# Will this change to a Trainium2 kernel pass its check?

The kernel runs 3 model parts in a row (aimv2, helium, llama1b) on the 8 cores of one Trainium2 chip. It is written with Tile and Bass and kept as a source tree under src/, which a build step joins into one file. The check builds it, runs it in the instruction-level simulator with the race detector on, and compares the outputs with a reference. The source before the change passes.

## The change

~~~diff
--- a/src/common/arena.py
+++ b/src/common/arena.py
@@ -25,7 +25,7 @@
 HELIUM = SimpleNamespace(
     norm=(1, 0), raw=((6, 7), (6, 7), (4, 5)), swapped=(4, 5, 7), scores=((6, 7), (6, 7), (4, 5)), weights=(0, 1), project=(2, 5), halves=(7, 6),
 )
-LLAMA1B = SimpleNamespace(chain=3, qkv=2, past=2, values=2, keys=(6, 4, 5, 2))
+LLAMA1B = SimpleNamespace(chain=3, qkv=2, past=2, values=2, keys=(6, 4, 6, 2))
 class Arena:
     def __init__(self, nc, stack):
         self.nc = nc
--- a/src/helium/loads.py
+++ b/src/helium/loads.py
@@ -12,7 +12,10 @@
     return [(raw, raw[:], k.ins[name][:, :].rearrange("(p t) c -> p t c", p=P)) for raw, name in ((b.cosn, "helium_cos"), (b.sinn, "helium_sin"))]
 def load_front(k, b, after):
     low, high = rows(k, b, 0), rows(k, b, 1)
-    k.stream.load("load_helium", [*angles(k, b), low[0], high[0], *low[1:], *high[1:]], after=after)
+    k.stream.load("load_helium", [low[0], high[0], low[1]], after=after)
+def load_rest(k, b, after):
+    low, high = rows(k, b, 0), rows(k, b, 1)
+    k.stream.load("load_helium_r", [low[2], *high[1:], *angles(k, b)], after=after)
 def load_back(k, b, after):
     src = k.ins["helium_w_o"][:, :].rearrange("(k p) c -> p k c", p=P)
     k.stream.load("load_helium_o", pieces(b.wo, b.wo[:], src, 8), after=after)
--- a/src/schedule.py
+++ b/src/schedule.py
@@ -69,20 +69,18 @@
         (queries, a, 0, 1), (scores, a, 0), (exponents, a, 2),
         (warm, 4, 2), (divide, a, 1), (weights, a, 1), (exponents, a, 3), (warm, 5, 2), (copy, a, 1, dve), (mix, a, 1), (send_mix, a, 1),
         (divide, a, 2), (weights, a, 2), (warm, 6, 1), (copy, a, 2, act), (exponents, a, 0), (mix, a, 2), (send_mix, a, 2),
-        (divide, a, 3), (weights, a, 3), (warm, 5, 2), (copy, a, 3, dve), (mix, a, 3), (send_mix, a, 3),
+        (divide, a, 3), (weights, a, 3), (warm, 5, 2), (copy, a, 3, dve), (mix, a, 3),
         (divide, a, 0), gain(dve, a.wg, range(1)), (warm, 4, 1),
-        (project, a, 1), (send_x1, a, 1), (weights, a, 0), (copy, a, 0, act), gain(dve, a.wg, range(1, 5)), (gains.turn, 4, 2), (mix, a, 0),
-        (project, a, 2), (send_x1, a, 2), gain(dve, a.wg, range(5, 8)), gain(act, a.wu, range(2)),
-        (project, a, 3), (send_x1, a, 3), (send_mix, a, 0), (h_loads.load_front, b, [a.x1s[3]]), gain(act, a.wu, range(2, 4)), (warm, 7, 1),
+        (project, a, 1), (send_x1, a, 1), (send_mix, a, 3), (weights, a, 0), (copy, a, 0, act), gain(dve, a.wg, range(1, 5)), (gains.turn, 4, 2), (mix, a, 0),
+        (project, a, 2), (send_x1, a, 2), (h_loads.load_front, b, [a.x1s[2]]), gain(dve, a.wg, range(5, 8)), gain(act, a.wu, range(4)), (warm, 7, 2),
         (sq, a, 1, dve), gain(dve, a.wu, range(4, 8)),
-        (up, a, 1, 0, range(4)), (sums, a, 1), (roots, a, 1), (up, a, 1, 0, range(4, 8)), (halve, a, 1), (activate, a, 1), (up, a, 1, 1), (multiply, a, 1), (warm, 7, 1),
-        (turn, a, 1), (down, a, 1, dve, act), (send_down, a, 1),
-        (sq, a, 2, dve), (up, a, 2, 0), (h_weights.twice, b), (sums, a, 2), (roots, a, 2), scale(dve, 0, 0, range(4)), (halve, a, 2), (activate, a, 2),
-        (up, a, 2, 1), (sq, a, 3, act), scale(dve, 0, 0, range(4, 8)), (multiply, a, 2), (h_weights.angles, b, (4, 5)), (warm, 2, 3), (turn, a, 2),
-        scale(act, 1, 0, range(4)), scale(dve, 0, 1, range(8)), (warm, 2, 2),
-        (a_fold.run, a, 1), (a_fold.send, a, 1), (project, a, 0), scale(act, 1, 0, range(4, 8)), (down, a, 2, act, act),
-        (send_down, a, 2), (h_weights.add_up, b, 0), (up, a, 3, 0), (sums, a, 3), (roots, a, 3), scale(dve, 1, 1, range(8)),
-        (h_weights.add_up, b, 1), (halve, a, 3), (activate, a, 3), (up, a, 3, 1), (send_x1, a, 0), (multiply, a, 3), (warm, 7, 1),
+        (up, a, 1, 0, range(4)), (sums, a, 1), (roots, a, 1), (up, a, 1, 0, range(4, 8)), (halve, a, 1), (activate, a, 1), (up, a, 1, 1), (multiply, a, 1),
+        (project, a, 3), (turn, a, 1), scale(dve, 0, 0, range(4)), (down, a, 1, dve, act), (send_down, a, 1), (h_loads.load_rest, b, [a.dns[1]]),
+        (sq, a, 2, dve), (up, a, 2, 0), scale(act, 1, 0, range(5)), (sums, a, 2), (roots, a, 2), scale(dve, 0, 0, range(4, 8)), (halve, a, 2), (activate, a, 2),
+        (up, a, 2, 1), (multiply, a, 2), (turn, a, 2), scale(act, 1, 0, range(5, 8)), (h_weights.twice, b), (warm, 2, 3),
+        (a_fold.run, a, 1), (a_fold.send, a, 1), (send_x1, a, 3), (send_mix, a, 0), (h_loads.load_back, b, [a.ys[1]]),
+        (h_weights.add_up, b, 0), scale(dve, 0, 1, range(8)), (h_weights.angles, b, (4, 5)), (down, a, 2, act, act), (send_down, a, 2),
+        scale(dve, 1, 1, range(8)), (h_weights.add_up, b, 1), (warm, 7, 2),
     ]
 def helium(k, a, b, c):
     act, dve = k.act, k.dve
@@ -92,29 +90,28 @@
     swap, values, table, rotate = h_qkv.swap, h_qkv.values, h_norm.table, h_qkv.rotate
     mix = lambda t, h: [(h_att.mix, b, t, h), (h_att.send, b, t, h)]
     return [
-        (sq, a, b, 0, act), (h_loads.load_back, b, [a.zR[0]]), (l_loads.load_queries, c, [a.zR[0]]),
+        (sq, a, b, 0, act), (l_loads.load_queries, c, [a.ys[1]]),
         (products, a, b, 0, 0), (rounded, b, 0, 0), (sums, b, 0), (roots, b, 0), (products, a, b, 0, 1), (swap, b, 0, 0),
         (products, a, b, 0, 2), (rounded, b, 0, 1), (rotate, b, 0, 0), (swap, b, 0, 1), (values, b, 0), (spread, b, 0), (table, b, 0), (rotate, b, 0, 1),
-        (warm, 4, 3),
-        (scores, b, 0, 0), (scores, b, 0, 1), (exponents, b, 0, 0), (exponents, b, 0, 1), (warm, 5, 5),
-        (divide, b, 0, 0), (divide, b, 0, 1), (weights, b, 0, 0, dve), (weights, b, 0, 1, act), (warm, 5, 1), *mix(0, 0), *mix(0, 1), (fold, a, 2), (send_z, a, 2), (turn, a, 3),
-        (down, a, 3, dve, act), (a_up.squares, a, 0, act), (up, a, 0, 0), (a_up.sums, a, 0), (a_up.roots, a, 0), (a_up.halve, a, 0), (a_up.activate, a, 0),
-        (up, a, 0, 1), (send_down, a, 3), (a_up.multiply, a, 0), (a_fold.all_rows, a, 1, act, 3),
-        (h_project.run, a, b, 0), (l_loads.load_front, c, [b.mixb[0]]), (l_enter.send, b, c),
+        (a_project.run, a, 0), (a_up.squares, a, 3, act), (warm, 5, 1),
+        (scores, b, 0, 0), (scores, b, 0, 1), (exponents, b, 0, 0), (exponents, b, 0, 1), (up, a, 3, 0),
+        (divide, b, 0, 0), (divide, b, 0, 1), (weights, b, 0, 0, dve), (weights, b, 0, 1, act), (a_up.sums, a, 3), (a_up.roots, a, 3), *mix(0, 0), *mix(0, 1), (fold, a, 2), (send_z, a, 2),
+        (a_up.halve, a, 3), (a_up.activate, a, 3), (up, a, 3, 1), (a_project.send, a, 0), (a_up.multiply, a, 3), (turn, a, 3), (down, a, 3, dve, act), (send_down, a, 3),
+        (h_project.run, a, b, 0), (l_loads.load_front, c, [b.mixb[0]]), (l_enter.send, b, c), (a_fold.all_rows, a, 1, act, 3), (l_qkv.tables, c),
         (sq, a, b, 1, dve), (products, a, b, 1, 0), (rounded, b, 1, 0), (sums, b, 1), (roots, b, 1),
         (products, a, b, 1, 1), (swap, b, 1, 0), (products, a, b, 1, 2), (rounded, b, 1, 1), (rotate, b, 1, 0), (swap, b, 1, 1), (values, b, 1),
         (spread, b, 1), (table, b, 1), (rotate, b, 1, 1), (fold, a, 3), (send_z, a, 3),
-        (scores, b, 1, 0), (scores, b, 1, 1), (turn, a, 0), (l_qkv.tables, c),
+        (scores, b, 1, 0), (scores, b, 1, 1),
         (exponents, b, 1, 0), (exponents, b, 1, 1), (l_enter.turn, c), (l_enter.gain, c),
-        (l_loads.load_cache, c, "k", [0, 1], [c.xR]), (l_loads.load_cache, c, "v", [0, 1], [c.xR]), (l_loads.load_back, c, [c.xR]),
+        (l_loads.load_cache, c, "k", [0, 1], [c.xR, a.ys[3]]), (l_loads.load_cache, c, "v", [0, 1], [c.xR]), (l_loads.load_back, c, [c.xR]),
         (l_qkv.products, c, 0), (l_enter.sums, c), (l_enter.roots, c), (l_qkv.scale_tables, c), (divide, b, 1, 0), (divide, b, 1, 1),
-        (l_qkv.products, c, 1), (l_qkv.rotate, c), (weights, b, 1, 0, act), (weights, b, 1, 1, act), *mix(1, 0), *mix(1, 1), keys[0], keys[1],
+        (l_qkv.products, c, 1), (a_up.squares, a, 0, act), (l_qkv.rotate, c), (weights, b, 1, 0, act), (weights, b, 1, 1, act), (up, a, 0, 0), (a_up.sums, a, 0), *mix(1, 0), *mix(1, 1), (a_up.roots, a, 0), (a_up.halve, a, 0), (a_up.activate, a, 0), (up, a, 0, 1), (a_up.multiply, a, 0), keys[0], keys[1],
         (l_scores.spread, c), keys[2], keys[3], (sq, a, b, 2, dve), (products, a, b, 2, 0), (l_scores.scores, c), (rounded, b, 2, 0), (products, a, b, 2, 1), (sums, b, 2), (roots, b, 2), (l_scores.exponents, c),
         (swap, b, 2, 0), (products, a, b, 2, 2), (rounded, b, 2, 1), (rotate, b, 2, 0), (values, b, 2), (spread, b, 2), (swap, b, 2, 1), (table, b, 2), (l_scores.divide, c),
         (rotate, b, 2, 1),
         (h_project.send, b, 0), (outputs.store_y0, a, 1), (outputs.store_y1, b, 0), (l_mix.turn, c), (scores, b, 2, 0), (scores, b, 2, 1), (exponents, b, 2, 0), (exponents, b, 2, 1),
         (l_mix.values, c), (l_mix.lift, c), (l_mix.send, c), (divide, b, 2, 0), (weights, b, 2, 0, act), (divide, b, 2, 1), *mix(2, 0), (weights, b, 2, 1, dve), *mix(2, 1),
-        (down, a, 0, act, act), (send_down, a, 0), (a_fold.all_rows, a, 2, dve, 1),
+        (turn, a, 0), (down, a, 0, act, act), (send_down, a, 0), (a_fold.all_rows, a, 2, dve, 1),
         (h_project.run, a, b, 1), (h_project.send, b, 1), (outputs.store_y0, a, 2), (h_project.run_first, a, b, 2),
         (l_project.run, b, c), (outputs.send_y2, c), (h_project.run_second, b, 2), (h_project.run_half, b, 2, 0), (h_project.send_half, b, 0), (h_project.run_half, b, 2, 1), (h_project.send_half, b, 1),
         (fold, a, 0), (a_fold.rows, a, 0), (a_fold.send_rows, a, 0),
~~~

## Review

The diff reorders src/schedule.py, splits load_front in src/helium/loads.py and moves one LLAMA1B keys bank from 5 to 6 in src/common/arena.py. Which orders did the schedule hold before the change around both hunks, and what precedes and follows the moved entries?

~~~text
$ cat -n src/schedule.py | sed -n '50,129p'
50	        (warm, 7, 6), (turn, a, 0), (copy, a, 0, dve), (squares, a, 0), (warm, 7, 1), CUT,
51	        (gains.turn, 7, 1), (warm, 7, 1), CUT,
52	        (turn, a, 1), (copy, a, 1, dve), (squares, a, 1), (turn, a, 2), (copy, a, 2, dve), (squares, a, 2), (warm, 7, 1),
53	        (turn, a, 3), (copy, a, 3, dve), (squares, a, 3), (warm, 7, 4), (a_norm.roots, a),
54	    ]
55	def aimv2(k, a, b, c):
56	    act, dve = k.act, k.dve
57	    scores, exponents, copy, mix, send_mix = a_att.scores, a_att.exponents, a_att.copy, a_att.mix, a_att.send
58	    divide, weights = a_att.divide, a_att.weights
59	    project, send_x1 = a_project.run, a_project.send
60	    gain = lambda lane, w, tiles: (a_up.gains, a, lane, w, tiles)
61	    scale = lambda lane, half, part, tiles: (h_weights.scale, b, lane, half, part, tiles)
62	    sq, up, sums, roots = a_up.squares, a_up.products, a_up.sums, a_up.roots
63	    halve, activate, multiply, turn, down, send_down = a_up.halve, a_up.activate, a_up.multiply, a_up.turn, a_down.run, a_down.send
64	    queries, keys, values = a_qkv.copy_queries, a_qkv.copy_keys, a_qkv.copy_values
65	    return [
66	        (a_qkv.gains_qk, a), (a_qkv.gains_v, a), (a_norm.diagonals, a), (a_qkv.products_qk, a),
67	        (a_qkv.products_v, a, range(6)), (queries, a, 1, 1), (keys, a), (queries, a, 2, 2),
68	        (scores, a, 1), (a_qkv.products_v, a, (6, 7)), (scores, a, 2), (scores, a, 3), (exponents, a, 1), (values, a),
69	        (queries, a, 0, 1), (scores, a, 0), (exponents, a, 2),
70	        (warm, 4, 2), (divide, a, 1), (weights, a, 1), (exponents, a, 3), (warm, 5, 2), (copy, a, 1, dve), (mix, a, 1), (send_mix, a, 1),
71	        (divide, a, 2), (weights, a, 2), (warm, 6, 1), (copy, a, 2, act), (exponents, a, 0), (mix, a, 2), (send_mix, a, 2),
72	        (divide, a, 3), (weights, a, 3), (warm, 5, 2), (copy, a, 3, dve), (mix, a, 3), (send_mix, a, 3),
73	        (divide, a, 0), gain(dve, a.wg, range(1)), (warm, 4, 1),
74	        (project, a, 1), (send_x1, a, 1), (weights, a, 0), (copy, a, 0, act), gain(dve, a.wg, range(1, 5)), (gains.turn, 4, 2), (mix, a, 0),
75	        (project, a, 2), (send_x1, a, 2), gain(dve, a.wg, range(5, 8)), gain(act, a.wu, range(2)),
76	        (project, a, 3), (send_x1, a, 3), (send_mix, a, 0), (h_loads.load_front, b, [a.x1s[3]]), gain(act, a.wu, range(2, 4)), (warm, 7, 1),
77	        (sq, a, 1, dve), gain(dve, a.wu, range(4, 8)),
78	        (up, a, 1, 0, range(4)), (sums, a, 1), (roots, a, 1), (up, a, 1, 0, range(4, 8)), (halve, a, 1), (activate, a, 1), (up, a, 1, 1), (multiply, a, 1), (warm, 7, 1),
79	        (turn, a, 1), (down, a, 1, dve, act), (send_down, a, 1),
80	        (sq, a, 2, dve), (up, a, 2, 0), (h_weights.twice, b), (sums, a, 2), (roots, a, 2), scale(dve, 0, 0, range(4)), (halve, a, 2), (activate, a, 2),
81	        (up, a, 2, 1), (sq, a, 3, act), scale(dve, 0, 0, range(4, 8)), (multiply, a, 2), (h_weights.angles, b, (4, 5)), (warm, 2, 3), (turn, a, 2),
82	        scale(act, 1, 0, range(4)), scale(dve, 0, 1, range(8)), (warm, 2, 2),
83	        (a_fold.run, a, 1), (a_fold.send, a, 1), (project, a, 0), scale(act, 1, 0, range(4, 8)), (down, a, 2, act, act),
84	        (send_down, a, 2), (h_weights.add_up, b, 0), (up, a, 3, 0), (sums, a, 3), (roots, a, 3), scale(dve, 1, 1, range(8)),
85	        (h_weights.add_up, b, 1), (halve, a, 3), (activate, a, 3), (up, a, 3, 1), (send_x1, a, 0), (multiply, a, 3), (warm, 7, 1),
86	    ]
87	def helium(k, a, b, c):
88	    act, dve = k.act, k.dve
89	    scores, exponents, divide, weights, keys = h_att.scores, h_att.exponents, h_att.divide, h_att.weights, l_cache.steps(k, c)
90	    up, turn, down, send_down, fold, send_z = a_up.products, a_up.turn, a_down.run, a_down.send, a_fold.run, a_fold.send
91	    sq, products, sums, roots, rounded, spread = h_norm.squares, h_qkv.products, h_norm.sums, h_norm.roots, h_qkv.rounded, h_norm.spread
92	    swap, values, table, rotate = h_qkv.swap, h_qkv.values, h_norm.table, h_qkv.rotate
93	    mix = lambda t, h: [(h_att.mix, b, t, h), (h_att.send, b, t, h)]
94	    return [
95	        (sq, a, b, 0, act), (h_loads.load_back, b, [a.zR[0]]), (l_loads.load_queries, c, [a.zR[0]]),
96	        (products, a, b, 0, 0), (rounded, b, 0, 0), (sums, b, 0), (roots, b, 0), (products, a, b, 0, 1), (swap, b, 0, 0),
97	        (products, a, b, 0, 2), (rounded, b, 0, 1), (rotate, b, 0, 0), (swap, b, 0, 1), (values, b, 0), (spread, b, 0), (table, b, 0), (rotate, b, 0, 1),
98	        (warm, 4, 3),
99	        (scores, b, 0, 0), (scores, b, 0, 1), (exponents, b, 0, 0), (exponents, b, 0, 1), (warm, 5, 5),
100	        (divide, b, 0, 0), (divide, b, 0, 1), (weights, b, 0, 0, dve), (weights, b, 0, 1, act), (warm, 5, 1), *mix(0, 0), *mix(0, 1), (fold, a, 2), (send_z, a, 2), (turn, a, 3),
101	        (down, a, 3, dve, act), (a_up.squares, a, 0, act), (up, a, 0, 0), (a_up.sums, a, 0), (a_up.roots, a, 0), (a_up.halve, a, 0), (a_up.activate, a, 0),
102	        (up, a, 0, 1), (send_down, a, 3), (a_up.multiply, a, 0), (a_fold.all_rows, a, 1, act, 3),
103	        (h_project.run, a, b, 0), (l_loads.load_front, c, [b.mixb[0]]), (l_enter.send, b, c),
104	        (sq, a, b, 1, dve), (products, a, b, 1, 0), (rounded, b, 1, 0), (sums, b, 1), (roots, b, 1),
105	        (products, a, b, 1, 1), (swap, b, 1, 0), (products, a, b, 1, 2), (rounded, b, 1, 1), (rotate, b, 1, 0), (swap, b, 1, 1), (values, b, 1),
106	        (spread, b, 1), (table, b, 1), (rotate, b, 1, 1), (fold, a, 3), (send_z, a, 3),
107	        (scores, b, 1, 0), (scores, b, 1, 1), (turn, a, 0), (l_qkv.tables, c),
108	        (exponents, b, 1, 0), (exponents, b, 1, 1), (l_enter.turn, c), (l_enter.gain, c),
109	        (l_loads.load_cache, c, "k", [0, 1], [c.xR]), (l_loads.load_cache, c, "v", [0, 1], [c.xR]), (l_loads.load_back, c, [c.xR]),
110	        (l_qkv.products, c, 0), (l_enter.sums, c), (l_enter.roots, c), (l_qkv.scale_tables, c), (divide, b, 1, 0), (divide, b, 1, 1),
111	        (l_qkv.products, c, 1), (l_qkv.rotate, c), (weights, b, 1, 0, act), (weights, b, 1, 1, act), *mix(1, 0), *mix(1, 1), keys[0], keys[1],
112	        (l_scores.spread, c), keys[2], keys[3], (sq, a, b, 2, dve), (products, a, b, 2, 0), (l_scores.scores, c), (rounded, b, 2, 0), (products, a, b, 2, 1), (sums, b, 2), (roots, b, 2), (l_scores.exponents, c),
113	        (swap, b, 2, 0), (products, a, b, 2, 2), (rounded, b, 2, 1), (rotate, b, 2, 0), (values, b, 2), (spread, b, 2), (swap, b, 2, 1), (table, b, 2), (l_scores.divide, c),
114	        (rotate, b, 2, 1),
115	        (h_project.send, b, 0), (outputs.store_y0, a, 1), (outputs.store_y1, b, 0), (l_mix.turn, c), (scores, b, 2, 0), (scores, b, 2, 1), (exponents, b, 2, 0), (exponents, b, 2, 1),
116	        (l_mix.values, c), (l_mix.lift, c), (l_mix.send, c), (divide, b, 2, 0), (weights, b, 2, 0, act), (divide, b, 2, 1), *mix(2, 0), (weights, b, 2, 1, dve), *mix(2, 1),
117	        (down, a, 0, act, act), (send_down, a, 0), (a_fold.all_rows, a, 2, dve, 1),
118	        (h_project.run, a, b, 1), (h_project.send, b, 1), (outputs.store_y0, a, 2), (h_project.run_first, a, b, 2),
119	        (l_project.run, b, c), (outputs.send_y2, c), (h_project.run_second, b, 2), (h_project.run_half, b, 2, 0), (h_project.send_half, b, 0), (h_project.run_half, b, 2, 1), (h_project.send_half, b, 1),
120	        (fold, a, 0), (a_fold.rows, a, 0), (a_fold.send_rows, a, 0),
121	        (a_fold.all_rows, a, 3, dve, 0), (outputs.close,), (outputs.store_last, a, b, c),
122	    ]
~~~

Lines 69 to 122 give the old order: send_x1 ran for groups 1, 2, 3, 0, and turn of group 0 stood at line 107. Tile slots and buffers may now be reused too early or held in a cycle. How does src/common/arena.py, changed at line 28, place tiles and PSUM banks?

~~~text
$ cat -n src/common/arena.py | sed -n '1,80p'
1	from types import SimpleNamespace
2	from src.common.types import BF16, F32, P
3	SLAB = 207 * 1024
4	BANKS = 8
5	K = 1024
6	ENTRY, ENTRY_KEYS, ENTRY_END = 0, 16 * K, 24 * K
7	WEIGHTS1, WEIGHTS1_END = 24 * K, 49 * K
8	WORK1, WORK1_END = 49 * K, 88 * K
9	SOFTMAX1 = WORK1
10	HEADS1 = WORK1 + 8 * K
11	HIDDEN1, HIDDEN1_END = WORK1 + 12 * K, WORK1 + 12 * K + 7040
12	DOWN1 = WORK1_END - 11 * K
13	WEIGHTS2, WEIGHTS2_END = 88 * K, 112 * K
14	TWIN2, TWIN2_END = WEIGHTS2 + 8 * K, WEIGHTS2 + 16 * K
15	WORK2, WORK2_END = 112 * K, 132 * K
16	CONSTS, CONSTS_END = 132 * K, 136 * K
17	RECEIVE, RECEIVE_END = 136 * K, 206 * K
18	assert RECEIVE_END <= SLAB
19	AIMV2 = SimpleNamespace(
20	    rows=(0, 1, 2, 3), q=4, k=5, v=6, table=7,
21	    scores=(0, 1, 2, 3), weights=(4, 7), mix=(5, 6), project=(7, 1, 2, 3),
22	    gate=(4, 4, 6, 4), up=(5, 5, 7, 5), hidden=(0, 1), third=(4, 4, 6, 4), down=((6, 7), (2, 3), (2, 3), (2, 3)),
23	    fold=(2, 6, 2, 2), out=(2, 3, 3, 3),
24	)
25	HELIUM = SimpleNamespace(
26	    norm=(1, 0), raw=((6, 7), (6, 7), (4, 5)), swapped=(4, 5, 7), scores=((6, 7), (6, 7), (4, 5)), weights=(0, 1), project=(2, 5), halves=(7, 6),
27	)
28	LLAMA1B = SimpleNamespace(chain=3, qkv=2, past=2, values=2, keys=(6, 4, 5, 2))
29	class Arena:
30	    def __init__(self, nc, stack):
31	        self.nc = nc
32	        self.slab = stack.enter_context(nc.sbuf_tensor("slab", [P, SLAB // 2], BF16))
33	        self.base = nc.sbuf_base - SLAB
34	        self.bank = [stack.enter_context(nc.psum_tensor(f"bank{i}", [P, 512], F32)) for i in range(BANKS)]
35	        self.used = {}
36	    def place(self, name, shape, dtype, at, end=SLAB):
37	        size = 2 if dtype == BF16 else 4
38	        for n in shape[1:]:
39	            size *= n
40	        assert at % 64 == 0 and at + size <= end, (name, at, size, end)
41	        tensor = self.nc.alloc_sbuf_tensor_at(name, list(shape), dtype, offset=self.base + at)
42	        self.used[name] = (at, at + size)
43	        return tensor, -(-(at + size) // 64) * 64
44	    def lay(self, places, at, end, prefix=""):
45	        out = {}
46	        for name, (shape, dtype) in places.items():
47	            out[name], at = self.place(prefix + name, shape, dtype, at, end)
48	        return out, at
49	def wide(bank):
50	    return bank.bitcast(BF16)
~~~

Arena places tiles at fixed byte offsets and fixed banks: AIMV2 gate is (4, 4, 6, 4) and up is (5, 5, 7, 5), so the banks stay while the order moves. Line 28 shows keys[2] at 5, which becomes 6. Which places name these regions, so that the SBUF layout can be read?

~~~text
$ grep -rnE 'WORK1|WORK2|WEIGHTS1|WEIGHTS2|TWIN2|HEADS1|HIDDEN1|DOWN1|SOFTMAX1|ENTRY|RECEIVE|CONSTS' src
src/aimv2/plan.py:5:ENTRY = {
src/aimv2/plan.py:53:RECEIVE = {
src/aimv2/plan.py:64:        self.lay(ENTRY, arena.ENTRY, arena.ENTRY_KEYS)
src/aimv2/plan.py:65:        self.lay(TURNED, arena.ENTRY_KEYS, arena.ENTRY_END)
src/aimv2/plan.py:66:        self.lay(SQUARE0, arena.RECEIVE + (TILES + 1) * KT * P * 2, arena.RECEIVE_END)
src/aimv2/plan.py:67:        self.lay(SQUARES, arena.ENTRY_KEYS, arena.ENTRY_END)
src/aimv2/plan.py:68:        self.lay(WEIGHTS, arena.WEIGHTS1, arena.WEIGHTS1_END)
src/aimv2/plan.py:69:        self.lay(SOFTMAX, arena.SOFTMAX1, arena.HEADS1)
src/aimv2/plan.py:70:        self.lay(HEADS, arena.HEADS1, arena.HIDDEN1)
src/aimv2/plan.py:71:        self.lay(ROWS, arena.HIDDEN1, arena.HIDDEN1_END)
src/aimv2/plan.py:72:        self.lay(WORK, arena.HIDDEN1_END, arena.DOWN1)
src/aimv2/plan.py:73:        self.lay(DOWN, arena.DOWN1, arena.WORK1_END)
src/aimv2/plan.py:74:        self.receive_end = self.receive(RECEIVE, arena.RECEIVE, arena.RECEIVE_END)
src/schedule.py:37:        k.gains = gains.Gains(k.arena, k.consts.end, arena.CONSTS_END)
src/common/arena.py:6:ENTRY, ENTRY_KEYS, ENTRY_END = 0, 16 * K, 24 * K
src/common/arena.py:7:WEIGHTS1, WEIGHTS1_END = 24 * K, 49 * K
src/common/arena.py:8:WORK1, WORK1_END = 49 * K, 88 * K
src/common/arena.py:9:SOFTMAX1 = WORK1
src/common/arena.py:10:HEADS1 = WORK1 + 8 * K
src/common/arena.py:11:HIDDEN1, HIDDEN1_END = WORK1 + 12 * K, WORK1 + 12 * K + 7040
src/common/arena.py:12:DOWN1 = WORK1_END - 11 * K
src/common/arena.py:13:WEIGHTS2, WEIGHTS2_END = 88 * K, 112 * K
src/common/arena.py:14:TWIN2, TWIN2_END = WEIGHTS2 + 8 * K, WEIGHTS2 + 16 * K
src/common/arena.py:15:WORK2, WORK2_END = 112 * K, 132 * K
src/common/arena.py:16:CONSTS, CONSTS_END = 132 * K, 136 * K
src/common/arena.py:17:RECEIVE, RECEIVE_END = 136 * K, 206 * K
src/common/arena.py:18:assert RECEIVE_END <= SLAB
src/common/gains.py:14:        at = arena.HIDDEN1
src/common/gains.py:16:            self.raw[name], at = self.place(arena_, name, at, arena.HIDDEN1_END)
src/common/consts.py:24:        self.tensors, self.end = arena_.lay(PLACES, arena.CONSTS, arena.CONSTS_END)
src/llama1b/plan.py:42:RECEIVE = {"mixR": ([P, CORES, 2, SEQS], BF16), "yN": ([SEQS, CORES, OUT], BF16)}
src/llama1b/plan.py:47:        self.lay(CACHE, arena.ENTRY, arena.ENTRY_END)
src/llama1b/plan.py:48:        self.lay(FRONT_A, arena.TWIN2, arena.TWIN2_END)
src/llama1b/plan.py:49:        self.lay(SPREAD, self.lay(FRONT_B, arena.WEIGHTS1, arena.WEIGHTS1 + 4 * arena.K), arena.WEIGHTS1 + 6 * arena.K)
src/llama1b/plan.py:50:        self.lay(BACK, arena.RECEIVE, arena.RECEIVE + 8 * arena.K)
src/llama1b/plan.py:51:        self.lay(EARLY, work_at, arena.WORK2_END)
src/llama1b/plan.py:52:        rows = arena.HIDDEN1
src/llama1b/plan.py:56:        self.receive(ENTER, arena.RECEIVE + 12 * arena.K, arena.RECEIVE_END)
src/llama1b/plan.py:58:        self.lay(TAIL, self.receive(RECEIVE, receive_at, arena.RECEIVE_END), arena.SLAB)
src/helium/plan.py:40:RECEIVE = {
(46 lines in all)
~~~

The grep shows src/aimv2/plan.py lines 53 to 74 lay the WEIGHTS1, HIDDEN1 and RECEIVE regions, and src/llama1b/plan.py lines 47 to 58 reuse ENTRY, TWIN2, WEIGHTS1, RECEIVE and HIDDEN1. Which aimv2 tiles, including x1 and MLP tiles of group 0 that now live later, sit at which offsets?

~~~text
$ cat -n src/aimv2/plan.py | sed -n '1,79p'
1	from src.aimv2.config import HIDDEN, KT, PARTS, STEP, TILES, TOKENS
2	from src.common import arena
3	from src.common.places import Places, per
4	from src.common.types import BF16, CORES, F32, P
5	ENTRY = {
6	    **per(TILES, "x", [P, KT * P], BF16),
7	    **per(2, "junk", [P, KT * P], BF16),
8	    "diag": ([P, 2, TILES, P], BF16),
9	    "table": ([P, TOKENS], F32),
10	}
11	TURNED = {"hT": ([P, KT, TOKENS], BF16)}
12	SQUARE = ([P, KT, P], BF16)
13	SQUARE0 = {"sq0": SQUARE}
14	SQUARES = {f"sq{t}": SQUARE for t in range(1, TILES)}
15	WEIGHTS = {
16	    **per(PARTS, "w1", [P, 2, STEP, P], BF16),
17	    "w1v": ([P, KT, P], BF16),
18	    "wo": ([P, KT, P], BF16),
19	    "wg": ([P, KT, HIDDEN], BF16),
20	    "wu": ([P, KT, HIDDEN], BF16),
21	    "wd": ([P, 3, KT * P], BF16),
22	}
23	SOFTMAX = {**per(TILES, "P", [P, TOKENS], BF16), **per(TILES, "PT", [P, TILES, P], BF16)}
24	HEADS = {
25	    "qT": ([P, TOKENS], BF16),
26	    "kT": ([P, TOKENS], BF16),
27	    "v": ([P, TILES, P], BF16),
28	}
29	ROWS = {
30	    **per(2, "tanh", [P, HIDDEN], F32),
31	    **per(2, "gate", [P, HIDDEN], F32),
32	    **per(2, "hid", [P, HIDDEN], BF16),
33	}
34	WORK = {
35	    "xs": ([P, TILES, P], BF16),
36	    **per(TILES, "mixs", [P, P], BF16),
37	    **per(TILES, "x1f", [P, P], F32),
38	    **per(TILES, "x1s", [P, P], BF16),
39	    **per(TILES, "ys", [P, P], BF16),
40	    **per(TILES, "yn", [P, P], BF16),
41	    "ssq": ([P, TILES], F32),
42	    "r": ([P, TILES], F32),
43	    "high": ([P, TILES], BF16),
44	    "low": ([P, TILES], F32),
45	    **per(TILES, "nmax", [P, 1], F32),
46	    **per(TILES, "rsum", [P, 1], F32),
47	    **per(TILES, "rinv", [P, 1], F32),
48	    **per(TILES, "mean", [P, 1], F32),
49	    **per(TILES, "rh", [P, 1], F32),
50	    **per(TILES, "c", [P, 1], F32),
51	}
52	DOWN = {**per(TILES, "dns", [P, KT, P], BF16), **per(TILES, "hidT", [P, 3, P], BF16)}
53	RECEIVE = {
54	    **per(TILES, "mixR", [P, CORES, P], BF16),
55	    **per(TILES, "x1R", [P, CORES, P], BF16),
56	    **per(TILES, "dnR", [P, CORES, P], BF16),
57	    **per(TILES - 1, "zR", [P, CORES, P], BF16),
58	    **per(TILES, "yN", [P, CORES, P], BF16),
59	}
60	class Plan(Places):
61	    def __init__(self, arena_):
62	        super().__init__(arena_, "a_")
63	        self.at = {}
64	        self.lay(ENTRY, arena.ENTRY, arena.ENTRY_KEYS)
65	        self.lay(TURNED, arena.ENTRY_KEYS, arena.ENTRY_END)
66	        self.lay(SQUARE0, arena.RECEIVE + (TILES + 1) * KT * P * 2, arena.RECEIVE_END)
67	        self.lay(SQUARES, arena.ENTRY_KEYS, arena.ENTRY_END)
68	        self.lay(WEIGHTS, arena.WEIGHTS1, arena.WEIGHTS1_END)
69	        self.lay(SOFTMAX, arena.SOFTMAX1, arena.HEADS1)
70	        self.lay(HEADS, arena.HEADS1, arena.HIDDEN1)
71	        self.lay(ROWS, arena.HIDDEN1, arena.HIDDEN1_END)
72	        self.lay(WORK, arena.HIDDEN1_END, arena.DOWN1)
73	        self.lay(DOWN, arena.DOWN1, arena.WORK1_END)
74	        self.receive_end = self.receive(RECEIVE, arena.RECEIVE, arena.RECEIVE_END)
~~~

The arena grep pointed to src/llama1b/plan.py lines 42 to 58 as a second user of WEIGHTS1, ENTRY, TWIN2, HIDDEN1 and RECEIVE. Which llama1b tiles lie there, at which offsets, against the aimv2 tiles that the diff keeps alive for longer?

~~~text
$ cat -n src/llama1b/plan.py | sed -n '1,75p'
1	from src.common import arena
2	from src.common.places import Places, per
3	from src.common.types import BF16, CORES, F32, P
4	from src.llama1b.config import GROUP, HEAD, HEADS, KT, OUT, PAIRS, PAST, QUARTERS, ROWS, SEQS, TILES
5	CACHE = {
6	    **per(2, "kc", [P, SEQS // 2, TILES, HEAD], BF16),
7	    "keysT": ([P, PAIRS, PAST], BF16),
8	    "vc": ([P, SEQS, TILES, HEAD], BF16),
9	}
10	FRONT_A = {"wq": ([P, KT, HEADS * HEAD], BF16)}
11	FRONT_B = {"wkv": ([P, 2, KT, HEAD], BF16)}
12	BACK = {"wo": ([P, KT, OUT], BF16)}
13	EARLY = {
14	    "cosn": ([P, 32], BF16),
15	    "sinn": ([P, 32], BF16),
16	    "ownT": ([SEQS, QUARTERS, P], BF16),
17	    "mixq": ([P, QUARTERS, HEAD], BF16),
18	    "trigr": ([P, 2, 2, 32], F32),
19	}
20	TURN_A = {"turnA": ([P, HEADS + 1, HEAD], F32), "vnew": ([SEQS, HEAD], BF16)}
21	TURN_B = {"turnB": ([P, HEADS + 1, HEAD], F32), "knew": ([P, SEQS], BF16)}
22	TURNED = {"turned": ([P, HEADS + 1, HEAD], BF16)}
23	SPREAD = {
24	    "spread": ([P, PAIRS * GROUP], BF16),
25	    "trig": ([P, 2, 2, 32], F32),
26	    "vparts": ([P, HEAD], BF16),
27	}
28	TAIL = {
29	    "sq": ([P, KT, SEQS], BF16),
30	    "xg": ([P, KT, GROUP], BF16),
31	    "weights": ([P, PAST + SEQS], BF16),
32	    "weightsT": ([P, TILES, ROWS], BF16),
33	    "mixs": ([P, 2, SEQS], BF16),
34	    "ys": ([SEQS, OUT], BF16),
35	    "mean": ([P, 1], F32),
36	    "r": ([P, 1], F32),
37	    "nmax": ([P, 3], F32),
38	    "rsum": ([P, 3], F32),
39	    "rinv": ([P, 1], F32),
40	}
41	ENTER = {"xR": ([SEQS, CORES, OUT], BF16)}
42	RECEIVE = {"mixR": ([P, CORES, 2, SEQS], BF16), "yN": ([SEQS, CORES, OUT], BF16)}
43	class Plan(Places):
44	    def __init__(self, arena_, work_at, receive_at):
45	        super().__init__(arena_, "l_")
46	        self.at = {}
47	        self.lay(CACHE, arena.ENTRY, arena.ENTRY_END)
48	        self.lay(FRONT_A, arena.TWIN2, arena.TWIN2_END)
49	        self.lay(SPREAD, self.lay(FRONT_B, arena.WEIGHTS1, arena.WEIGHTS1 + 4 * arena.K), arena.WEIGHTS1 + 6 * arena.K)
50	        self.lay(BACK, arena.RECEIVE, arena.RECEIVE + 8 * arena.K)
51	        self.lay(EARLY, work_at, arena.WORK2_END)
52	        rows = arena.HIDDEN1
53	        self.lay(TURN_A, rows, rows + 1408)
54	        self.lay(TURN_B, rows + 2 * 1408, rows + 3 * 1408)
55	        self.lay(TURNED, rows + 4 * 1408, rows + 4 * 1408 + 704)
56	        self.receive(ENTER, arena.RECEIVE + 12 * arena.K, arena.RECEIVE_END)
57	        enter = self.received
58	        self.lay(TAIL, self.receive(RECEIVE, receive_at, arena.RECEIVE_END), arena.SLAB)
59	        self.received += enter
~~~

The plans show llama1b xR at RECEIVE + 12K, where aimv2 x1R2 begins (mixR, then x1R, if the receive lay is consecutive), wo over mixR, and turnA, turnB and turned at HIDDEN1, over the aimv2 tanh, gate and hid tiles. What guards the remote write into xR?

~~~text
$ cat -n src/llama1b/enter.py | sed -n '1,60p'
1	from src.common import consts, norms
2	from src.common.arena import LLAMA1B, wide
3	from src.common.types import ALU, P
4	from src.llama1b.config import EPS, GAIN, KT, SEQS, STAT
5	BANK = LLAMA1B.chain
6	def send(k, b, c):
7	    k.exchange.gather(c.xR[:], b.ys[0][1 : 2 * SEQS : 2, :], "R b c -> S b R c")
8	def turn(k, c):
9	    bank = k.bank[BANK]
10	    k.take(k.pe, BANK)
11	    columns = c.xR[:].rearrange("b r c -> b (r c)").rearrange("b (p u) -> b u p", u=KT)
12	    for u in range(KT):
13	        inst = k.nc.tensor.transpose(wide(bank)[:, u * SEQS : (u + 1) * SEQS], columns[:, u, :], k.consts.ident[0:SEQS, 0:SEQS])
14	    c.at["turned"] = k.pe.add(inst)
15	    k.pe.over(c.xR)
16	def gain(k, c):
17	    bank = k.bank[BANK]
18	    x = wide(bank)[:, 0 : KT * SEQS].rearrange("p (u b) -> p u b", u=KT)
19	    columns = k.consts.gains2[:, GAIN : GAIN + KT].unsqueeze(2).to_broadcast([P, KT, SEQS])
20	    k.take(k.dve, "llama tables")
21	    k.dve.wait(c.at["turned"])
22	    gained = c.at["gained"] = k.dve.add(k.nc.vector.tensor_tensor(c.xg[:, :, 0:SEQS], x, columns, ALU.mult))
23	    k.dve.over(bank, c.xg)
24	    k.act.wait(gained)
25	    c.at["squared"] = k.give(norms.square(k, k.act, c.sq[:], x), BANK)
26	    k.act.over(bank, c.sq)
27	def sums(k, c):
28	    bank = k.bank[BANK]
29	    k.take(k.pe, BANK)
30	    k.pe.wait(c.at["squared"])
31	    squares = c.sq[:].rearrange("p j b -> p (j b)")
32	    c.at["summed"] = k.pe.add(k.nc.tensor.matmul(bank[:, 0 : KT * SEQS], k.consts.ones[:], squares, start=True, stop=True))
33	    k.pe.over(c.sq, bank)
34	def roots(k, c):
35	    bank = k.bank[BANK]
36	    own = k.consts.means[:].unsqueeze(1).to_broadcast([P, KT, SEQS])
37	    k.dve.wait(c.at["summed"])
38	    squares = bank[:, 0 : KT * SEQS].rearrange("p (j b) -> p j b", j=KT)
39	    n = k.dve.add(k.nc.vector.scalar_tensor_tensor(c.sq[:], squares, EPS / KT / consts.STAT[STAT], own, ALU.add, ALU.mult, accum_out=c.mean[:]))
40	    k.give(n, BANK)
41	    k.dve.over(bank, c.sq)
42	    k.pool.wait(n)
43	    c.at["rooted"] = k.pool.add(norms.inverse_root(k, c.r[:], c.mean[:]))
44	    k.pool.over(c.mean, c.r)
~~~

The diff moves a_up.squares, products, halve, activate and multiply for groups 0 and 3, and the plan put rows tiles at HIDDEN1. Which tiles and PSUM banks do these steps of group 0 and group 3 use, on which engines, and which waits do they carry?

~~~text
$ cat -n src/aimv2/mlp_up.py | sed -n '1,80p'
1	from src.aimv2.config import EPS, GAIN_M, HID, HIDDEN, KT, STAT, turn_of
2	from src.common import norms
3	from src.common.arena import AIMV2, wide
4	from src.common.types import ACT, ALU, P
5	GATE, UP, TURN = AIMV2.gate, AIMV2.up, AIMV2.hidden
6	def gains(k, p, lane, w, tiles):
7	    for i in tiles:
8	        g = k.consts.gains1[:, GAIN_M + i : GAIN_M + i + 1]
9	        if lane is k.act:
10	            n = lane.add(k.nc.scalar.activation(w[:, i, :], w[:, i, :], ACT.Copy, scale=g))
11	        else:
12	            n = lane.add(lane.engine.tensor_scalar(w[:, i, :], w[:, i, :], g, None, ALU.mult))
13	        p.at["gained", id(w), i] = n
14	    lane.over(w)
15	def squares(k, p, t, lane):
16	    p.at["squared", t] = norms.square(k, lane, p.sq[t][:], p.x1R[t][:])
17	    lane.over(p.x1R[t], p.sq[t])
18	def products(k, p, t, part, tiles=range(KT)):
19	    nc, (number, w) = k.nc, ((GATE[t], p.wg), (UP[t], p.wu))[part]
20	    bank = k.bank[number]
21	    if tiles[0] == 0:
22	        k.take(k.pe, number)
23	    for j in tiles:
24	        k.pe.wait(p.at.get(("gained", id(w), j)))
25	        inst = nc.tensor.matmul(bank[:, 0:HIDDEN], p.x1R[t][:, j, :], w[:, j, :], start=j == 0, stop=j == KT - 1)
26	    p.at["multiplied", t, part] = k.pe.add(inst)
27	    k.pe.over(p.x1R[t], w, bank)
28	def sums(k, p, t):
29	    p.at["summed", t] = norms.sums(k, TURN[turn_of(t) % 2], p.sq[t], STAT, p.at["squared", t])
30	def roots(k, p, t):
31	    p.at["rooted", t] = norms.root(k, TURN[turn_of(t) % 2], p.mean[t], p.rh[t], 4 * EPS, p.at["summed", t])
32	def halve(k, p, t):
33	    k.dve.wait(p.at["rooted", t])
34	    p.at["halved", t] = k.dve.add(k.nc.vector.scalar_tensor_tensor(p.c[t][:], p.rh[t][:], 2.0, p.rh[t][:], ALU.mult, ALU.mult))
35	    k.dve.over(p.rh[t], p.c[t])
36	def activate(k, p, t):
37	    nc, i = k.nc, turn_of(t) % 2
38	    gate = k.bank[GATE[t]]
39	    k.take(k.act, ("tanh", i))
40	    k.act.wait(p.at["multiplied", t, 0], p.at["rooted", t])
41	    n = k.act.add(nc.scalar.activation(p.tanh[i][:], gate[:, 0:HIDDEN], ACT.Tanh, scale=p.rh[t][:]))
42	    k.act.over(p.rh[t])
43	    k.take(k.dve, ("gate", i))
44	    k.dve.wait(n)
45	    n = k.dve.add(nc.vector.scalar_tensor_tensor(p.gate[i][:], p.tanh[i][:], 1.0, gate[:, 0:HIDDEN], ALU.add, ALU.mult))
46	    p.at["gated", t] = k.give(n, GATE[t], ("tanh", i))
47	    k.dve.over(gate, p.tanh[i], p.gate[i])
48	def multiply(k, p, t):
49	    nc, i = k.nc, turn_of(t) % 2
50	    up = k.bank[UP[t]]
51	    k.take(k.dve, ("hid", i))
52	    k.dve.wait(p.at["multiplied", t, 1], p.at["gated", t], p.at["halved", t])
53	    for j, (first, w) in enumerate(HID):
54	        cols = slice(first, first + w)
55	        n = k.dve.add(nc.vector.scalar_tensor_tensor(p.hid[i][:, cols], up[:, cols], p.c[t][:], p.gate[i][:, cols], ALU.mult, ALU.mult))
56	        p.at["hidden", t, j] = n
57	    k.give(n, UP[t], ("gate", i))
58	    k.dve.over(up, p.gate[i], p.c[t], p.hid[i])
59	def turn(k, p, t):
60	    nc, i = k.nc, turn_of(t) % 2
61	    for j, (first, w) in enumerate(HID):
62	        number = (TURN[i], TURN[1 - i], AIMV2.third[t])[j]
63	        out = wide(k.bank[number])[0:w, 0:P]
64	        k.take(k.pe, number)
65	        k.pe.wait(p.at["hidden", t, j])
66	        n = k.pe.add(nc.tensor.transpose(out, p.hid[i][:, first : first + w], k.consts.ident[:]))
67	        k.act.wait(n)
68	        p.at["turned", t, j] = k.give(k.act.add(nc.scalar.copy(p.hidT[t][0:w, j, :], out)), number)
69	        k.act.over(k.bank[number], p.hidT[t])
70	    k.give(n, ("hid", i))
71	    k.pe.over(p.hid[i])
~~~

Lines 36 to 71 of src/aimv2/mlp_up.py show take and give on tanh, gate and hid of slot turn_of(t) % 2; src/llama1b/enter.py names xR, with no lock on it there. The diff now runs group 0 between l_qkv.products 1, rotate and keys. Do the llama steps that write turnA, turnB and turned take those same locks?

~~~text
$ cat -n src/llama1b/qkv.py | sed -n '1,80p'
1	from src.common.arena import LLAMA1B
2	from src.common.types import ACT, ALU, P
3	from src.llama1b.config import COLUMNS, GROUP, GROUPS, HEAD, HEADS, KT
4	BANK = LLAMA1B.qkv
5	N = HEADS + 1
6	def tables(k, c):
7	    g, pool = k.nc.gpsimd, k.pool
8	    for i, sign in enumerate((-1.0, 1.0)):
9	        pool.add(g.tensor_copy(c.trig[:, 0, i, :], c.cosn[:]))
10	        n = pool.add(g.tensor_scalar(c.trig[:, 1, i, :], c.sinn[:], sign, None, ALU.mult))
11	    c.at["trig"] = n
12	    pool.add(g.memset(c.ownT[:], 0.0))
13	    pool.add(g.memset(c.xg[:], 0.0))
14	    k.give(pool.add(g.memset(c.spread[:], 0.0)), "llama tables")
15	    pool.over(c.cosn, c.sinn, c.trig, c.spread, c.ownT, c.xg)
16	def scale_tables(k, c):
17	    k.act.wait(c.at["rooted"], c.at["trig"])
18	    c.at["trigr"] = k.act.add(k.nc.scalar.activation(c.trigr[:], c.trig[:], ACT.Copy, scale=c.r[:]))
19	    k.act.over(c.r, c.trig, c.trigr)
20	def products(k, c, part):
21	    nc, bank, q = k.nc, k.bank[BANK], HEADS * HEAD
22	    if part == 0:
23	        k.take(k.pe, BANK)
24	        k.pe.wait(c.at["gained"])
25	    for first in range(part * KT // 2, (part + 1) * KT // 2, GROUPS):
26	        for cols, weights in ((slice(0, q), lambda i: c.wq[:, i, :]), (slice(q, COLUMNS), lambda i: c.wkv[:, :, i, :])):
27	            for g in range(GROUPS):
28	                i, rows = first + g, slice(g * GROUP, (g + 1) * GROUP)
29	                one = dict(start=i == g and cols.start == 0, stop=i >= KT - GROUPS and cols.start == q)
30	                inst = nc.tensor.matmul(bank[rows, cols], c.xg[:, i, :], weights(i), **one)
31	    c.at["multiplied"] = k.pe.add(inst)
32	    k.pe.over(c.xg, c.wq, c.wkv, bank)
33	def rotate(k, c):
34	    nc, dve, bank = k.nc, k.dve, k.bank[BANK]
35	    heads = bank[:, 0 : N * HEAD].rearrange("b (h s e) -> b h s e", h=N, s=2)
36	    cos = c.trigr[:, 0, :, :].unsqueeze(1).to_broadcast([P, N, 2, 32])
37	    turnA, turnB = (x[:].rearrange("b h (s e) -> b h s e", s=2) for x in (c.turnA, c.turnB))
38	    dve.wait(c.at["multiplied"], c.at["trigr"])
39	    dve.add(nc.vector.tensor_tensor(turnA, heads, cos, ALU.mult))
40	    for s in range(2):
41	        sin = c.trigr[:, 1, s, :].unsqueeze(1).to_broadcast([P, N, 32])
42	        n = dve.add(nc.vector.tensor_tensor(turnB[:, :, s, :], heads[:, :, 1 - s, :], sin, ALU.mult))
43	    dve.wait(n)
44	    c.at["rotated"] = dve.add(nc.vector.tensor_tensor(c.turned[:], c.turnA[:], c.turnB[:], ALU.add))
45	    n = dve.add(nc.vector.tensor_scalar(c.vparts[:], bank[:, N * HEAD : COLUMNS], c.r[:], None, ALU.mult))
46	    c.at["vparts"] = k.give(n, BANK)
47	    dve.over(k.bank[BANK], c.r, c.trigr, c.vparts, c.turnA, c.turnB, c.turned)
~~~

The diff moves squares and products of group 3 into the helium phase, and Plan names from src/helium/plan.py have not been seen. Which lines define take, give, over, gather and turn_of?

~~~text
$ grep -rnE 'def (take|give|over|turn_of|gather|load|wait|receive|norm_sums|sums|root|run|send|scale|twice|angles|add_up)\(|self\.lay\(|^ORDER|^KEYS|BANK ?=|BANKS ?=' src
src/aimv2/config.py:3:ORDER = (1, 2, 3, 0)
src/aimv2/config.py:11:def turn_of(t):
src/aimv2/project.py:5:def run(k, p, t):
src/aimv2/project.py:17:def send(k, p, t):
src/aimv2/plan.py:64:        self.lay(ENTRY, arena.ENTRY, arena.ENTRY_KEYS)
src/aimv2/plan.py:65:        self.lay(TURNED, arena.ENTRY_KEYS, arena.ENTRY_END)
src/aimv2/plan.py:66:        self.lay(SQUARE0, arena.RECEIVE + (TILES + 1) * KT * P * 2, arena.RECEIVE_END)
src/aimv2/plan.py:67:        self.lay(SQUARES, arena.ENTRY_KEYS, arena.ENTRY_END)
src/aimv2/plan.py:68:        self.lay(WEIGHTS, arena.WEIGHTS1, arena.WEIGHTS1_END)
src/aimv2/plan.py:69:        self.lay(SOFTMAX, arena.SOFTMAX1, arena.HEADS1)
src/aimv2/plan.py:70:        self.lay(HEADS, arena.HEADS1, arena.HIDDEN1)
src/aimv2/plan.py:71:        self.lay(ROWS, arena.HIDDEN1, arena.HIDDEN1_END)
src/aimv2/plan.py:72:        self.lay(WORK, arena.HIDDEN1_END, arena.DOWN1)
src/aimv2/plan.py:73:        self.lay(DOWN, arena.DOWN1, arena.WORK1_END)
src/aimv2/fold.py:5:def run(k, p, t):
src/aimv2/fold.py:15:def send(k, p, t):
src/aimv2/attention.py:30:def send(k, p, t):
src/aimv2/mlp_down.py:4:def run(k, p, t, *lanes):
src/aimv2/mlp_down.py:21:def send(k, p, t):
src/aimv2/mlp_up.py:28:def sums(k, p, t):
src/schedule.py:31:def run(tc, ins, outs):
src/common/arena.py:4:BANKS = 8
src/common/gains.py:20:def load(k, name):
src/common/core.py:15:    def take(self, lane, *names):
src/common/core.py:24:    def give(self, mark, *names):
src/common/stream.py:7:    def load(self, name, loads, queue="sync", after=(), cap=None):
src/common/lanes.py:24:    def wait(self, *marks):
src/common/lanes.py:31:    def over(self, *tensors):
src/common/places.py:14:    def receive(self, places, at, end):
src/common/places.py:16:        at = self.lay(places, at, end)
src/common/exchange.py:16:    def gather(self, received, sent, pattern, **sizes):
src/common/norms.py:14:def sums(k, number, sq, stat, squared):
src/common/norms.py:21:def root(k, number, mean, r, eps, summed):
src/build.py:158:def load(name):
src/llama1b/mix.py:59:def send(k, c):
src/llama1b/project.py:4:BANK = LLAMA1B.chain
src/llama1b/project.py:5:def run(k, b, c):
src/llama1b/plan.py:47:        self.lay(CACHE, arena.ENTRY, arena.ENTRY_END)
src/llama1b/plan.py:48:        self.lay(FRONT_A, arena.TWIN2, arena.TWIN2_END)
src/llama1b/plan.py:49:        self.lay(SPREAD, self.lay(FRONT_B, arena.WEIGHTS1, arena.WEIGHTS1 + 4 * arena.K), arena.WEIGHTS1 + 6 * arena.K)
(66 lines in all)
~~~

src/aimv2/config.py line 3 gives ORDER (1, 2, 3, 0), so group 0 likely uses rows slot 1, apart from turnA, turnB and turned, which lie in slot 0. More serious: up(a, 3, 1) reads x1R3 and now stands after mix(0, 1); xR begins at RECEIVE + 12K. Does gather in src/common/exchange.py wait for the receiving core?

~~~text
$ cat -n src/common/exchange.py | sed -n '1,60p'
1	from contextlib import contextmanager
2	from concourse import mybir
3	from src.common.types import CORES, EVERYONE
4	NODE = 128
5	class Exchange:
6	    def __init__(self, tc, handle):
7	        self.tc, self.cc = tc, handle
8	        self.free = list(handle.sems)
9	        self.sent, self.count, self.sources = self.free.pop(0), 0, []
10	    def broadcast(self, received, sent, **pattern):
11	        sem = self.free.pop(0)
12	        inc = self.cc.remote_dma_broadcast_einops(received, sent, remote_sem=sem, local_sem=self.sent, **pattern)
13	        self.count += self.tc.nc.gpsimd.remote_dma_broadcast_local_sem_inc
14	        self.sources.append(sent)
15	        self.cc.wait_inc(sem, inc, acquire=[received])
16	    def gather(self, received, sent, pattern, **sizes):
17	        self.broadcast(received, sent, repeat=pattern, sizes=sizes or None)
18	    def scatter(self, received, sent, pattern):
19	        self.broadcast(received, sent, rearrange=pattern)
20	    def close(self):
21	        self.cc.wait_inc(self.sent, self.count, acquire_for_writing=self.sources, block_collective=True)
22	    def store(self, pairs):
23	        for arm in self.tc.SwitchCoreId([mybir.EngineType.SP], n=NODE):
24	            if arm.logical % CORES == 0:
25	                for dst, src in pairs:
26	                    self.tc.nc.sync.dma_start(dst, src)
27	@contextmanager
28	def opened(tc, buffers, count):
29	    with tc.collective(replica_groups=EVERYONE, shared_outs=[b[:] for b in buffers], sems=count) as handle:
30	        yield Exchange(tc, handle)
~~~

Lines 10 to 17 of src/common/exchange.py show a broadcast, followed by wait_inc with acquire=[received]. Nothing there asks whether a peer still reads x1R3. Does the library say whether wait_inc holds the sending queue until all peers' data have come, or only the readers?

~~~text
$ grep -rnE 'wait_inc|block_collective|shared_outs' docs
(library or docs, not printed)
~~~

Whether the sender's queue stops at wait_inc stays open. Does h_project.run of group 0, which stands before l_enter.send, wait for anything that a peer sends after up(a, 3, 1)?

~~~text
$ cat -n src/helium/project.py | sed -n '1,60p'
1	from src.common import matmul
2	from src.common.arena import HELIUM
3	from src.common.types import CORES, P, ds
4	from src.helium.config import HEADS, KT, OUT
5	HALVES = HELIUM.halves
6	def load_own(k, b):
7	    k.nc.sync.dma_start(b.own[:], k.consts.ident[:, ds((k.pid % 4) * (OUT // KT), OUT // KT)])
8	def residual(k, a, b, t, out, rows):
9	    by_tile = out.rearrange("p (i j) -> p j i", j=KT)
10	    for j in range(KT):
11	        inst = k.nc.tensor.matmul(by_tile[:, j, :], a.zR[t][:, j, :], b.own[:, rows], start=j == 0, stop=False)
12	    return inst
13	def parts(b, t, h, cols):
14	    mix = (b.mixa, b.mixb)[h][t]
15	    return [(mix[:, r, :], b.wo[:, HEADS * r + h, cols]) for r in range(CORES)]
16	def run_first(k, a, b, t):
17	    k.take(k.pe, *HALVES)
18	    for j, number in enumerate(HALVES):
19	        inst = residual(k, a, b, t, k.bank[number][:, 0:P], slice(j * P // KT, (j + 1) * P // KT))
20	    k.pe.add(inst)
21	    k.pe.over(a.zR[t], b.own, *(k.bank[number] for number in HALVES))
22	def run_second(k, b, t):
23	    for j, number in enumerate(HALVES):
24	        inst = matmul.accumulate(k.nc, k.bank[number][:, 0:P], parts(b, t, 0, slice(j * P, (j + 1) * P)), start=False, stop=False)
25	    k.pe.add(inst)
26	    k.pe.over(b.mixa[t], b.wo, *(k.bank[number] for number in HALVES))
27	def run_half(k, b, t, j):
28	    number = HALVES[j]
29	    out = k.bank[number][:, 0:P]
30	    n = k.pe.add(matmul.accumulate(k.nc, out, parts(b, t, 1, slice(j * P, (j + 1) * P)), start=False))
31	    k.pe.over(b.mixb[t], b.wo, k.bank[number])
32	    k.act.wait(n)
33	    k.give(k.act.add(k.nc.scalar.copy(b.half[j][:], out)), number)
34	    k.act.over(k.bank[number], b.half[j])
35	def send_half(k, b, j):
36	    k.exchange.gather(b.halfN[j][:], b.half[j][:], "R p c -> S p R c")
37	def send(k, b, t):
38	    k.exchange.gather(b.yN[t][:], b.ys[t][:], "R p c -> S p R c")
39	def run(k, a, b, t):
40	    nc, number = k.nc, HELIUM.project[t]
41	    out = k.bank[number][:, 0:OUT]
42	    k.take(k.pe, number)
43	    residual(k, a, b, t, out, slice(0, OUT // KT))
44	    for h in range(HEADS):
45	        inst = matmul.accumulate(nc, out, parts(b, t, h, slice(0, OUT)), start=False, stop=h == HEADS - 1)
46	    n = k.pe.add(inst)
47	    k.pe.over(b.mixa[t], b.mixb[t], b.wo, a.zR[t], b.own)
48	    k.act.wait(n)
49	    b.at["projected", t] = k.give(k.act.add(nc.scalar.copy(b.ys[t][:], out)), number)
50	    k.act.over(k.bank[number], b.ys[t])
~~~

src/helium/project.py lines 39 to 50 show run waiting on zR[0], mixa[0], mixb[0] and local tiles, none of which names the output of up(a, 3, 1). The open point is a hold by wait_inc on the sending queue. Does the check report two unordered accesses to the memory of x1R3?

## Verdict

1. The change runs up(a, 3, 1) after mix(0, 0), mix(0, 1), fold 2 and send_z 2. Before, schedule lines 84 to 85 ran it ahead of Helium.
2. That product reads x1R3 on PE (mlp_up.py 25). If receive lays tiles consecutively, with 2 KiB per tile, x1R2 and x1R3 cover RECEIVE + 12K to + 16K. xR begins at + 12K (llama1b/plan.py 56) and likely spans 4 KiB, so it overlaps x1R3.
3. enter.send writes xR on the peers from ys[0] (enter.py 6 to 7). gather has no ready signal (exchange.py 10 to 17).
4. The chain was: a peer's PE finished up(a, 3, 1), then computed its mixes and sent them; the sender's project read mixa[0] and mixb[0], made ys[0] and sent xR. Now the peer sends its mixes before that read, and project (project.py 39 to 50) reads zR[0] and the mixes, nothing later. The remote write can meet the read.
5. Rows: llama turnA, turnB and turned fill slot 0, while group 0 likely has slot 1. Group 3 precedes rotate, and PE order plus the wait for multiplied likely cover hid0.
6. Open: whether wait_inc after send_down 3 holds the sending queue until all dnR3 arrive, which would close step 4; bank 6 for keys[2]; the loads of load_rest and load_back; the lock order of banks 0 and 1. Step 4 weighs most.

Forecast: data race.

## The check

~~~text
tile_stack_aimv2_helium_llama1b.py: 45 modules, 1743 lines
E   concourse.bass_interp.WorkerRaceCondition: Worker process crashed during simulation: 1 (exit code 1), 2 (exit code 1), 3 (exit code 1), 4 (exit code 1), 5 (exit code 1), 6 (exit code 1), 7 (exit code 1), 8 (exit code 1)
E   Worker 1 raised bass_rust.RaceCondition: Multi-core race on timed_kernel/l_xR_326: prior op issued by core 0, current op issued by core 4 (detected on core 0)
E   WRITE(timed_kernel/l_xR_326) without proper synchronization with prior op READ(timed_kernel/a_x1R3_210) which is core 0 PE instruction #408, but this WRITE is only synchronized with core 0 PE instructions through #398.
E   Prior Instruction I-1526 :  PE Matmult out=[dt.float32@bank5_set:[[512, 128], [1, 352]]] in=[dt.bfloat16@timed_kernel/a_wu_127_set+352:[[2816, 128], [1, 352]], dt.bfloat16@timed_kernel/a_x1R3_210_set+128:[[1024, 128], [1, 128]]] start_tensor_calc=False stop_tensor_calc=False tile_size=(128, 128) tile_position=(0, 0)  layer=timed_kernel
E   Current Instruction I-1638 :  PL RemoteDMABroadcastHostgenTriggerAnt wait:S[collective_8_88]>=16 out=[dt.bfloat16@timed_kernel/l_xR_326_set:[[2048, 16], [1, 2048]]] in=[dt.bfloat16@timed_kernel/h_ys0_246_set+256:[[512, 16], [1, 256]]] contiguous_bytes=512 remote_sem=133 remote_sem_name=collective_16_88 local_sem_update=SyncUpdate(sync_type='semaphore', id=117, ant_name='collective_0_88', update_mode='sem-add-imm', update_value=16, update_reg=None) src_stride_d=0 src_stride_i=524288 src_stride_j=0 dst_stride_s=512 dst_stride_i=262144 dst_stride_j=0 dim_i=16 dim_j=1 dst_shared=False cce=0 cce_dtype=0 replica_group_size=8 port_peer_only=False  layer=timed_kernel
E   Prior READ AP: PhysicalAccessPattern(ap=[[1024, 128], [1, 128]], offset=128, dtype=dt.bfloat16, dynamic_ap_info=None, memref='timed_kernel/a_x1R3_210', memsetref='timed_kernel/a_x1R3_210_set', shape_register=None, bass_ap=None)
E   Current WRITE AP: PhysicalAccessPattern(ap=[[2048, 16], [1, 256]], offset=1024, dtype=dt.bfloat16, dynamic_ap_info=None, memref='timed_kernel/l_xR_326', memsetref='timed_kernel/l_xR_326_set', shape_register=None, bass_ap=None)
E   Shadow view of prior READ:624
E   Shadow view of current WRITE:856
E   Prior Instruction Traceback:
E     File "test_sim_stack_aimv2_helium_llama1b.py", line 1161, in test_tile_stack_aimv2_helium_llama1b
E       _rtest()
E     File "test_sim_stack_aimv2_helium_llama1b.py", line 867, in test_tile_stack_aimv2_helium_llama1b
E       _ret = tile_stack_aimv2_helium_llama1b_kernel(tc, ins, outs)
E     File "src/main.py:14, in tile_stack_aimv2_helium_llama1b_kernel
E       schedule__run(tc, ins, outs)
E     File "src/schedule.py:41, in schedule__run
E       common_play__play(k, "helium", schedule__helium(k, a, b, c))
E     File "src/common/play.py:17, in common_play__play
E       flush()
E     File "src/common/play.py:10, in flush
E       fn(k, *args)
E     File "src/aimv2/mlp_up.py:25, in aimv2_mlp_up__products
E       inst = nc.tensor.matmul(bank[:, 0:aimv2_config__HIDDEN], p.x1R[t][:, j, :], w[:, j, :], start=j == 0, stop=j == aimv2_config__KT - 1)
E   Current Instruction Traceback:
E     File "test_sim_stack_aimv2_helium_llama1b.py", line 1161, in test_tile_stack_aimv2_helium_llama1b
E       _rtest()
E     File "test_sim_stack_aimv2_helium_llama1b.py", line 867, in test_tile_stack_aimv2_helium_llama1b
E       _ret = tile_stack_aimv2_helium_llama1b_kernel(tc, ins, outs)
E     File "src/main.py:14, in tile_stack_aimv2_helium_llama1b_kernel
E       schedule__run(tc, ins, outs)
E     File "src/schedule.py:41, in schedule__run
E       common_play__play(k, "helium", schedule__helium(k, a, b, c))
E     File "src/common/play.py:18, in common_play__play
E       step[0](k, *step[1:])
E     File "src/llama1b/enter.py:7, in llama1b_enter__send
E       k.exchange.gather(c.xR[:], b.ys[0][1 : 2 * llama1b_config__SEQS : 2, :], "R b c -> S b R c")
E     File "src/common/exchange.py:17, in gather
E       self.broadcast(received, sent, repeat=pattern, sizes=sizes or None)
E     File "src/common/exchange.py:12, in broadcast
...
E       trigger = self.tc.nc.gpsimd.remote_dma_broadcast_einops(
E     File "concourse/bass.py", line 830, in remote_dma_broadcast_einops
E   (The other workers' errors are in this exception's `raised`, and on stderr.)
1 failed
~~~

## Finding the cause

The answer is yes: core 4's write into xR met core 0's PE read of x1R3, instruction 408, while the write was synchronized only through PE instruction 398. Which engine runs the Helium mixes, and which lines take banks in src/helium/attention.py, so that it can be seen whether up(a, 3, 1) may stand ahead of mix(0, 0)?

~~~text
$ grep -rnE 'k\.take|k\.give|exchange|^def |^[A-Z, ]+ = .*HELIUM|tensor\.(matmul|transpose)' src/helium/attention.py
5:def slot(t, h):
7:def scores(k, b, t, h):
10:    k.take(k.pe, number)
12:    nc.tensor.matmul(bank[:, 0:keys], b.qkT[:, h, t * P : keys], b.qkT[:, HEADS, 0:keys], start=True, stop=False)
13:    b.at["scored", i] = k.pe.add(nc.tensor.matmul(bank[:, t * P : keys], k.consts.ident[:], k.consts.causal[:], start=False, stop=True))
15:def exponents(k, b, t, h):
17:    k.take(k.act, ("P", slot(t, h)))
21:def divide(k, b, t, h):
24:def weights(k, b, t, h, lane):
27:    k.give(n, ("P", s))
28:    k.take(lane, ("PT", s))
30:def mix(k, b, t, h):
34:    k.give(n, ("PT", s))
36:    k.give(k.act.add(k.nc.scalar.copy((b.mixsa, b.mixsb)[h][t][:], bank[:, 0:P])), number)
38:def send(k, b, t, h):
39:    k.exchange.gather((b.mixa, b.mixb)[h][t][:], (b.mixsa, b.mixsb)[h][t][:], "R p c -> S p R c")
~~~

Some of the take and give calls guard banks, and bank 5 is UP[3] in src/common/arena.py line 22. What do take and give check in src/common/core.py, so that an earlier take of bank 5 by up(a, 3, 1) can be judged against the steps between?

~~~text
$ cat -n src/common/core.py | sed -n '1,50p'
1	from src.common.arena import Arena
2	from src.common.consts import Consts
3	from src.common.lanes import Lanes
4	from src.common.stream import Stream
5	class Core(Lanes):
6	    def __init__(self, tc, ins, outs, stack):
7	        super().__init__(tc)
8	        self.nc, self.ins, self.outs = tc.nc, ins, outs
9	        self.arena = Arena(tc.nc, stack)
10	        self.bank = self.arena.bank
11	        self.consts = Consts(self.arena, self.touched)
12	        self.stream = Stream(tc)
13	        self.exchange = None
14	        self.held, self.busy = {}, set()
15	    def take(self, lane, *names):
16	        self.wait_for(lane, *names)
17	        for name in names:
18	            if isinstance(name, int):
19	                assert name not in self.busy, f"bank {name} is still in use"
20	                self.busy.add(name)
21	    def wait_for(self, lane, *names):
22	        assert not self.busy & set(names), f"of banks {names} one is still in use"
23	        lane.wait(*(self.held.get(name) for name in names))
24	    def give(self, mark, *names):
25	        for name in names:
26	            self.held[name] = mark
27	            self.busy.discard(name)
28	        return mark
~~~

Lines 30 to 39 of src/helium/attention.py show a PE mix, an ACT copy of it into mixsa or mixsb, and its gather; src/common/core.py lines 15 to 28 refuse a bank still in use. Is the race gone with up(a, 3, 1) ahead of both mixes, with bank 5 unclaimed between?

Core 4's l_enter.send writes xR on core 0 while nothing orders it after core 0's PE matmul 408, the bank 5 product of x1R3 and wu, which is up(a, 3, 1) (UP[3] is 5). The write follows PE instruction 398 at most. xR lies over x1R3 and gather has no ready signal. The receiver's zR[0] and mixes are what the sender's h_project.run(0) needs before ys[0] and xR. The old schedule ran up(a, 3, 1) before those mixes, so they vouched for the read. The change puts it after *mix(0, 0), *mix(0, 1), fold 2 and send_z 2, so the mixes no longer do. The patch lets the PE run the product first, as it already does for up(a, 3, 0); group 3 then still stays in the Helium phase.

~~~diff
--- a/src/schedule.py
+++ b/src/schedule.py
@@ -95,8 +95,8 @@
         (products, a, b, 0, 2), (rounded, b, 0, 1), (rotate, b, 0, 0), (swap, b, 0, 1), (values, b, 0), (spread, b, 0), (table, b, 0), (rotate, b, 0, 1),
         (a_project.run, a, 0), (a_up.squares, a, 3, act), (warm, 5, 1),
         (scores, b, 0, 0), (scores, b, 0, 1), (exponents, b, 0, 0), (exponents, b, 0, 1), (up, a, 3, 0),
-        (divide, b, 0, 0), (divide, b, 0, 1), (weights, b, 0, 0, dve), (weights, b, 0, 1, act), (a_up.sums, a, 3), (a_up.roots, a, 3), *mix(0, 0), *mix(0, 1), (fold, a, 2), (send_z, a, 2),
-        (a_up.halve, a, 3), (a_up.activate, a, 3), (up, a, 3, 1), (a_project.send, a, 0), (a_up.multiply, a, 3), (turn, a, 3), (down, a, 3, dve, act), (send_down, a, 3),
+        (divide, b, 0, 0), (divide, b, 0, 1), (weights, b, 0, 0, dve), (weights, b, 0, 1, act), (a_up.sums, a, 3), (a_up.roots, a, 3), (up, a, 3, 1), *mix(0, 0), *mix(0, 1), (fold, a, 2), (send_z, a, 2),
+        (a_up.halve, a, 3), (a_up.activate, a, 3), (a_project.send, a, 0), (a_up.multiply, a, 3), (turn, a, 3), (down, a, 3, dve, act), (send_down, a, 3),
         (h_project.run, a, b, 0), (l_loads.load_front, c, [b.mixb[0]]), (l_enter.send, b, c), (a_fold.all_rows, a, 1, act, 3), (l_qkv.tables, c),
         (sq, a, b, 1, dve), (products, a, b, 1, 0), (rounded, b, 1, 0), (sums, b, 1), (roots, b, 1),
         (products, a, b, 1, 1), (swap, b, 1, 0), (products, a, b, 1, 2), (rounded, b, 1, 1), (rotate, b, 1, 0), (swap, b, 1, 1), (values, b, 1),
~~~

The check likely passes: each core's mixes of group 0 follow its last read of x1R3 on PE, so the write into xR is ordered after it. Bank 5 is likely free from up(a, 3, 1) to multiply. The unread load and bank changes remain the main doubt.

~~~text
tile_stack_aimv2_helium_llama1b.py: 45 modules, 1743 lines
Relative error of output 0 in the simulator: 3.684e-03
Relative error of output 1 in the simulator: 6.046e-03
Relative error of output 2 in the simulator: 7.658e-03
1 passed
~~~

## Why

In src/schedule.py the change moved (up, a, 3, 1), a PE product that reads x1R3, behind mix(0, 0) and mix(0, 1). The llama1b tile xR overlaps x1R3, and l_enter.send writes it on the other cores from ys[0], which h_project.run makes from zR[0] and the received mixes. Those mixes no longer followed the read. The first run reported a RaceCondition: core 4's write of xR against core 0's PE instruction 408, synchronized only through 398. Moving the product ahead of both mixes made the check pass; it then also preceded fold 2 and send_z 2, which the runs do not separate.

To carry away: in these runs the write of xR held when each core's last product on x1R3 stood ahead of its group 0 Helium mixes, and raced when it stood behind them.

Read before the verdict: src/schedule.py:50-129, src/common/arena.py:1-80, src/aimv2/plan.py:1-79, src/llama1b/plan.py:1-75, src/llama1b/enter.py:1-60, src/aimv2/mlp_up.py:1-80, src/llama1b/qkv.py:1-80, src/common/exchange.py:1-60, src/helium/project.py:1-60.
